# Will this change to a Trainium2 kernel pass its check?

The kernel runs 3 model parts in a row (bertl, olmo1, exaone) on the 8 cores of one Trainium2 chip. It is written with Tile and Bass and kept as a source tree under src/, which a build step joins into one file. The check builds it, runs it in the instruction-level simulator with the race detector on, and compares the outputs with a reference. The source before the change passes.

## The change

~~~diff
--- a/src/bertl/attend.py
+++ b/src/bertl/attend.py
@@ -1,6 +1,7 @@
 from src.bertl.flip import flip, target
 from src.common.base import ACT, ALU, BF, P, X
 from src.common.order import end
+from src.common.warm import fill
 UNITS = [(b, i, h) for b in range(2) for i in range(3) for h in range(2)]
 N = len(UNITS)
 def project(k, w, b, bank):
@@ -32,6 +33,7 @@
                 nc.tensor.wait_ge(out_ve.sem, 1 if u == 0 else 5)
                 nc.tensor.wait_ge(out_ac.sem, 1 if u == 0 else 3)
             e = slice(h * 64, h * 64 + 64)
+            fill(k, sbank[u % 3], 2)
             scored.up(nc.tensor.matmul(sbank[u % 3][:, 0:384], t[f"b_qt{b}"][e, i * P : (i + 1) * P], t[f"b_kt{b}"][e, :], start=True, stop=True))
         def turn(u):
             nc.tensor.wait_ge(scaled.sem, u + 1)
@@ -148,7 +150,7 @@
                 send_mix(0)
         send_mix(1)
         end(ends, made, t["b_wq"], t["b_wk"], t["b_wv"], t["b_xt0"], t["b_xt1"], *(t[f"b_x{i}"] for i in (3, 4, 5)))
-        end(ends, mixed, *(t[f"b_{n}{b}"] for n in ("qt", "kt", "v", "pT") for b in range(2)), t["ident"], t["b_p"])
+        end(ends, mixed, *(t[f"b_{n}{b}"] for n in ("qt", "kt", "v", "pT") for b in range(2)), t["ident"], t["zero"], t["b_p"])
         end(ends, out_ac, t["b_mix"], t["b_bk"], *k.bank)
         end(ends, out_ve, t["b_bq"], t["b_bv"])
         end(ends, by_ve, *k.bank)
--- a/src/bertl/loads.py
+++ b/src/bertl/loads.py
@@ -20,11 +20,11 @@
         at = pid * g.tok + (256 if n == "A" else 0)
         for q in range(g.parts):
             k.nc.sync.dma_start(out=t[f"b_xo{n}"][q * g.tok : (q + 1) * g.tok, :], in_=k.ins["bertl_x"][bass.ds(at, g.tok), q * g.width : (q + 1) * g.width])
+    vectors(k, ROWS[:3])
     k.stream.feed("b_wup", [(t["b_wup"], [(t["b_wup"][:], k.ins["bertl_w_up"][:, :].rearrange("(k p) c -> p k c", p=P))])])
     k.stream.feed("b_wdn", [(t["b_wdn"], [(t["b_wdn"][:], k.ins["bertl_w_down"][:, :].rearrange("(p j) c -> p j c", p=P))])])
-def vectors(k):
-    for r, v in ROWS:
-        for n, g in GROUPS:
-            for dst, src in spread(k.t[f"b_{r}{n}"], k.ins[f"bertl_{v}"], g):
-                k.nc.gpsimd.dma_start(out=dst, in_=src)
+def vectors(k, which):
+    k.stream.feed("b_rows", [(k.t[f"b_{r}{n}"], spread(k.t[f"b_{r}{n}"], k.ins[f"bertl_{v}"], g)) for n, g in GROUPS for r, v in which])
+def third(k):
+    vectors(k, ROWS[3:])
 
--- a/src/common/consts.py
+++ b/src/common/consts.py
@@ -11,6 +11,7 @@
     ("half", 2848, (P, 1), F32),
     ("eps5", 2880, (P, 2), F32),
     ("eps6", 2912, (P, 2), F32),
+    ("zero", 2944, (P, 1), BF),
 ]
 def table(first, last):
     return [(*row, first, last) for row in TABLE]
@@ -22,7 +23,7 @@
             nc.gpsimd.affine_select(t[name][:], t[name][:], pattern=[[-1, P]], compare_op=ALU.not_equal, fill=value, base=-s, channel_multiplier=1)
     def keep(name, pattern, op, value, base=0, mult=1):
         nc.gpsimd.affine_select(t[name][:], t[name][:], pattern=pattern, compare_op=op, fill=value, base=base, channel_multiplier=mult)
-    for name in ("ident", "causal", "swap", "mean2", "mean4", "eye16"):
+    for name in ("zero", "ident", "causal", "swap", "mean2", "mean4", "eye16"):
         fill(name, 0.0)
     fill("ones", 1.0)
     fill("own16", 1.0)
--- a/src/common/stream.py
+++ b/src/common/stream.py
@@ -10,7 +10,7 @@
             done = {}
             with self.k.tc.tile_critical(name=f"{name}{i}", done=done):
                 if gate and not i:
-                    queue.wait_ge(gate.sem, gate.past + gate.n + 1)
+                    queue.wait_ge(gate[0].sem, gate[0].past + gate[0].n + gate[1])
                 for tensor, parts in loads[i : i + RING]:
                     sem = self.sems[self.i % RING]
                     self.i += 1
--- /dev/null
+++ b/src/common/warm.py
@@ -0,0 +1,12 @@
+from src.common.base import P
+from src.common.order import end
+def fill(k, bank, n):
+    zero = k.t["zero"]
+    for _ in range(n):
+        ins = k.nc.tensor.matmul(bank[:], zero[:].to_broadcast([P, P]), zero[:].to_broadcast([P, 512]), start=True, stop=True, skip_group_check=True)
+    return ins
+def bridge(k, bank, n):
+    with k.section("warm") as ends:
+        k.pe[2].up(fill(k, k.bank[bank], n))
+        end(ends, k.pe[2], k.bank[bank], k.t["zero"])
+
--- a/src/olmo1/attend.py
+++ b/src/olmo1/attend.py
@@ -1,5 +1,6 @@
 from src.common.base import ACT, ALU, BF, P, X
 from src.common.order import end
+from src.common.warm import fill
 UNITS = [(h, i) for h in range(2) for i in range(4)]
 N = len(UNITS)
 def run(k):
@@ -19,6 +20,7 @@
             if u >= 3:
                 nc.tensor.wait_ge(exped.sem, u - 2)
             bank, m = sbank[u % 3], width(u)
+            fill(k, bank, 2)
             nc.tensor.matmul(bank[:, 0:m], t[f"o_q{h}"][:, i * P : m], t[f"o_k{h}"][:, 0:m], start=True, stop=False)
             scored.up(nc.tensor.matmul(bank[:, i * P : m], t["ident"][:], t["causal"][:], start=False, stop=True))
         def turn(u):
@@ -90,7 +92,7 @@
             if u == 6:
                 send_mix(0)
         send_mix(1)
-        end(ends, mixed, *(t[f"o_{n}{h}"] for n in "qk" for h in range(2)), t["o_v"], p, pT, t["ident"], t["causal"])
+        end(ends, mixed, *(t[f"o_{n}{h}"] for n in "qk" for h in range(2)), t["o_v"], p, pT, t["ident"], t["causal"], t["zero"])
         for h in range(2):
             end(ends, sent, t[f"o_mix{h}"], mbank[h], at=h + 1)
         end(ends, by_ve, *sbank, *tbank, sm)
--- a/src/olmo1/loads.py
+++ b/src/olmo1/loads.py
@@ -8,8 +8,8 @@
         k.stream.feed("o_cs", [(t[f"o_cs{i}"], [(t[f"o_cs{i}"][:, :, h * 64 : h * 64 + 64], src) for h in range(2)])])
     vecs = [(t["vecs"][16 * i : 16 * i + 16, :], I[n][:].rearrange("(k p) -> k p", p=P)) for i, n in enumerate(("olmo1_g_a", "exaone_g_a2", "exaone_g_m2"))]
     k.stream.feed("vecs", [(t["vecs"], vecs)])
-def projections(k):
-    k.stream.feed("o_raw", [(k.t[f"o_raw{n}"], [(k.t[f"o_raw{n}"][:], k.ins[f"olmo1_w_{n}"][:, :].rearrange("(k p) c -> p k c", p=P))]) for n in "qkv"])
+def projections(k, names):
+    k.stream.feed("o_raw", [(k.t[f"o_raw{n}"], [(k.t[f"o_raw{n}"][:], k.ins[f"olmo1_w_{n}"][:, :].rearrange("(k p) c -> p k c", p=P))]) for n in names])
 def output(k, lo, hi, gate=None):
     wo = k.ins["olmo1_w_o"]
     k.stream.feed(f"o_wo{lo}", [(k.t[f"o_wo{i}"], [(k.t[f"o_wo{i}"][:], wo[i * P : (i + 1) * P, :])]) for i in range(lo, hi)], gate=gate)
--- a/src/schedule.py
+++ b/src/schedule.py
@@ -5,6 +5,7 @@
 from src.common.base import BF
 from src.common.exchange import gather, meeting, scatter
 from src.common.first import Stores, to_first
+from src.common.warm import bridge
 from src.exaone import attend as e_attend, close as e_close, ffn as e_ffn, keys as e_keys, loads as e_loads, out as e_out
 from src.exaone import plan as e_plan, qkv as e_qkv
 from src.olmo1 import attend as o_attend, close as o_close, enter as o_enter, ffn as o_ffn, fold as o_fold, loads as o_loads, out as o_out
@@ -23,13 +24,16 @@
     t = k.t
     b_loads.first(k)
     consts.make(k.nc, t)
-    b_loads.vectors(k)
+    b_loads.second(k)
     o_loads.first(k)
-    b_loads.second(k)
-    o_loads.projections(k)
+    o_loads.projections(k, "qk")
+    b_loads.third(k)
+    o_loads.projections(k, "v")
+    bridge(k, 7, 8)
     b_flip.run(k)
     b_attend.run(k)
     o_tables.run(k)
+    bridge(k, 7, 10)
     with meeting(k, [t["b_got"]]) as m:
         scatter(m, 0, t["b_got"][:], t["b_mix"][:])
     o_fold.run(k, "q")
@@ -40,8 +44,9 @@
             gather(m, i, t[f"b_xg{n}"][:], t[f"b_x1t{n}"][:])
     o_fold.run(k, "k")
     o_fold.run(k, "v")
-    o_loads.output(k, 0, 8, gate=k.pe[0])
-    e_loads.past(k, "k")
+    bridge(k, 7, 16)
+    e_loads.past(k, "k", gate=(k.pe[0], 1))
+    o_loads.output(k, 0, 6)
     b_ffn.up(k, "A")
     with meeting(k, [t[f"b_yg{i}"] for i in range(3)]) as m:
         for i in range(2):
@@ -50,7 +55,7 @@
         b_ffn.up(k, "B")
         b_ffn.down(k, "B", 0, 8, t["b_yp2"])
         scatter(m, 2, t["b_yg2"][:], t["b_yp2"][:])
-    o_loads.hidden(k, "g", gate=k.pe[3])
+    o_loads.hidden(k, "g")
     b_close.run(k, "A", ["b_yg0", "b_yg1"])
     with meeting(k, [t["o_ng"]]) as m:
         o_enter.run(k)
@@ -58,9 +63,10 @@
     b_close.run(k, "B", ["b_yg2"])
     o_enter.residual(k)
     e_keys.run(k)
+    bridge(k, 7, 10)
 def olmo1(k):
     t = k.t
-    o_loads.output(k, 8, 16, gate=k.pe[0])
+    o_loads.output(k, 6, 16, gate=(k.pe[0], 1))
     o_loads.hidden(k, "u")
     o_qkv.run(k)
     y0 = {n: k.nc.dram_tensor(f"y0{n}", [8, 128, g.width], BF) for n, g in GROUPS}
@@ -72,12 +78,14 @@
     with meeting(k, [t["o_got0"], t["o_got1"]]) as m:
         for h in range(2):
             scatter(m, h, t[f"o_got{h}"][:], t[f"o_mix{h}"][:])
+    bridge(k, 7, 12)
     o_out.project(k)
     with meeting(k, [t["o_hgA"], t["o_hgB"]]) as m:
         for i, n in enumerate("AB"):
             o_out.norm(k, n)
             gather(m, i, t[f"o_hg{n}"][:], t[f"o_ht{n}"][:])
-    o_loads.down(k, gate=k.pe[0])
+    bridge(k, 6, 14)
+    o_loads.down(k, gate=(k.pe[0], 1))
     e_loads.attention(k)
     e_loads.past(k, "v")
     o_ffn.gate_up(k, "A", 0, 16)
~~~

## Review

The diff puts a tile zero at offset 2944 of the table in src/common/consts.py, changes the form of gate in src/common/stream.py and moves several feeds. Which lines of src/ name zero, gate or the pe semaphores, and which modules lay out the tiles?

~~~text
$ grep -rnE '"zero"|gate=|gate\[|\bpe\[|\.pe\b|def table|table\(|294[0-9]|2976|class Sem|\.past' src
src/olmo1/tables.py:5:    pe, ve = k.pe[0], k.ve[0]
src/olmo1/close.py:5:    pe, ve = k.pe[3], k.ve[3]
src/olmo1/plan.py:5:def table():
src/olmo1/enter.py:7:    ve, pe = k.ve[3], k.pe[3]
src/olmo1/ffn.py:5:    made = {"g": k.pe[0], "u": k.pe[1]}
src/olmo1/ffn.py:40:    made, by_ve, by_ac = k.pe[2], k.ve[1], k.ac[1]
src/olmo1/loads.py:13:def output(k, lo, hi, gate=None):
src/olmo1/loads.py:15:    k.stream.feed(f"o_wo{lo}", [(k.t[f"o_wo{i}"], [(k.t[f"o_wo{i}"][:], wo[i * P : (i + 1) * P, :])]) for i in range(lo, hi)], gate=gate)
src/olmo1/loads.py:16:def hidden(k, n, gate=None):
src/olmo1/loads.py:18:    k.stream.feed(f"o_w{n}", [(k.t[f"o_w{n}{i}"], [(k.t[f"o_w{n}{i}"][:], src[i * 256 : (i + 1) * 256, :].rearrange("(k p) c -> p k c", p=P))]) for i in range(8)], gate=gate)
src/olmo1/loads.py:21:def down(k, gate=None):
src/olmo1/loads.py:23:    k.stream.feed("o_wd", [(k.t[f"o_wd{j}"], [(k.t[f"o_wd{j}"][:], wd[j * P : (j + 1) * P, :])]) for j in range(8)], gate=gate)
src/olmo1/attend.py:7:    scored, flipped, mixed, _ = k.pe
src/olmo1/attend.py:51:            maxed.up(nc.vector.tensor_reduce(sm[:, u % 4, 0:1], sbank[u % 3][:, 0 : width(u)], X, ALU.max, negate=True))
src/olmo1/qkv.py:7:    made, swapped, valued, _ = k.pe
src/olmo1/out.py:6:    nc, t, made = k.nc, k.t, k.pe[0]
src/olmo1/out.py:21:    ve, pe, kept = k.ve[3], k.pe[3], k.ac[3]
src/bertl/flip.py:11:    flipped, by_ve, by_ac = k.pe[0], k.ve[0], k.ac[0]
src/bertl/close.py:7:    ve, pe = k.ve[3], k.pe[3]
src/bertl/plan.py:4:def table():
src/bertl/ffn.py:6:    made, done = k.pe[0], k.ac[0]
src/bertl/ffn.py:22:    made, by_ve, by_ac = k.pe[1], k.ve[0], k.ac[1]
src/bertl/attend.py:17:    scored, flipped, made, mixed = k.pe
src/bertl/attend.py:83:            maxed.up(nc.vector.tensor_reduce(sm[:, u % 4, 0:1], sbank[u % 3][:, 0:384], X, ALU.max, negate=True))
src/bertl/out.py:6:    nc, t, made = k.nc, k.t, k.pe[0]
src/bertl/out.py:21:    ve, pe = k.ve[3], k.pe[3]
src/schedule.py:15:    for table in (consts.table("start", "end"), b_plan.table(), o_plan.table(), e_plan.table()):
src/schedule.py:43:    o_loads.output(k, 0, 8, gate=k.pe[0])
src/schedule.py:44:    e_loads.past(k, "k")
src/schedule.py:53:    o_loads.hidden(k, "g", gate=k.pe[3])
src/schedule.py:63:    o_loads.output(k, 8, 16, gate=k.pe[0])
src/schedule.py:80:    o_loads.down(k, gate=k.pe[0])
src/schedule.py:82:    e_loads.past(k, "v")
src/common/stream.py:6:    def feed(self, name, loads, queue=None, gate=None):
src/common/stream.py:13:                    queue.wait_ge(gate.sem, gate.past + gate.n + 1)
src/common/order.py:4:        self.sem, self.n, self.past = tc.alloc_semaphore(name), 0, 0
src/common/order.py:14:        self.counts = [*self.pe, *self.ac, *self.ve, *self.po]
src/common/order.py:19:            c.past, c.n = c.past + c.n, 0
src/common/rows.py:13:    nc, t, ve, pe, po = k.nc, k.t, k.ve[3], k.pe[3], k.po[2]
src/common/rows.py:42:    nc, t, ve, pe = k.nc, k.t, k.ve[3], k.pe[3]
(56 lines in all)
~~~

The grep showed feed's gate in src/common/stream.py line 13, sections' counters in src/common/order.py and table assembly at src/schedule.py line 15, but 16 of 56 lines went unprinted, so other modules stay unlisted. Which sections run in which order in src/schedule.py, and where do the old gates stand?

~~~text
$ cat -n src/schedule.py | sed -n '1,80p'
1	from src.bertl import attend as b_attend, close as b_close, ffn as b_ffn, flip as b_flip, loads as b_loads, out as b_out
2	from src.bertl import plan as b_plan
3	from src.bertl.config import GROUPS
4	from src.common import consts
5	from src.common.base import BF
6	from src.common.exchange import gather, meeting, scatter
7	from src.common.first import Stores, to_first
8	from src.exaone import attend as e_attend, close as e_close, ffn as e_ffn, keys as e_keys, loads as e_loads, out as e_out
9	from src.exaone import plan as e_plan, qkv as e_qkv
10	from src.olmo1 import attend as o_attend, close as o_close, enter as o_enter, ffn as o_ffn, fold as o_fold, loads as o_loads, out as o_out
11	from src.olmo1 import plan as o_plan, qkv as o_qkv, tables as o_tables
12	LIFE = ["start", "b_flip", "b_qkv", "b_attend", "b_out", "b_up", "b_down", "b_close", "o_enter", "e_keys", "o_qkv", "o_attend", "o_out"]
13	LIFE += ["o_ffnA", "o_closeA", "e_qkv", "e_attend", "e_flip", "e_mix", "o_upB", "e_out", "e_norm", "e_ffn", "o_downB", "o_closeB", "e_close", "end"]
14	def place(k, arena):
15	    for table in (consts.table("start", "end"), b_plan.table(), o_plan.table(), e_plan.table()):
16	        arena.place(table, LIFE)
17	def run(k):
18	    k.stores = Stores(k)
19	    bertl(k)
20	    olmo1(k)
21	    group_b(k)
22	def bertl(k):
23	    t = k.t
24	    b_loads.first(k)
25	    consts.make(k.nc, t)
26	    b_loads.vectors(k)
27	    o_loads.first(k)
28	    b_loads.second(k)
29	    o_loads.projections(k)
30	    b_flip.run(k)
31	    b_attend.run(k)
32	    o_tables.run(k)
33	    with meeting(k, [t["b_got"]]) as m:
34	        scatter(m, 0, t["b_got"][:], t["b_mix"][:])
35	    o_fold.run(k, "q")
36	    b_out.project(k)
37	    with meeting(k, [t["b_xgA"], t["b_xgB"]]) as m:
38	        for i, (n, g) in enumerate(GROUPS):
39	            b_out.norm(k, n, g)
40	            gather(m, i, t[f"b_xg{n}"][:], t[f"b_x1t{n}"][:])
41	    o_fold.run(k, "k")
42	    o_fold.run(k, "v")
43	    o_loads.output(k, 0, 8, gate=k.pe[0])
44	    e_loads.past(k, "k")
45	    b_ffn.up(k, "A")
46	    with meeting(k, [t[f"b_yg{i}"] for i in range(3)]) as m:
47	        for i in range(2):
48	            b_ffn.down(k, "A", 4 * i, 4 * i + 4, t[f"b_yp{i}"])
49	            scatter(m, i, t[f"b_yg{i}"][:], t[f"b_yp{i}"][:])
50	        b_ffn.up(k, "B")
51	        b_ffn.down(k, "B", 0, 8, t["b_yp2"])
52	        scatter(m, 2, t["b_yg2"][:], t["b_yp2"][:])
53	    o_loads.hidden(k, "g", gate=k.pe[3])
54	    b_close.run(k, "A", ["b_yg0", "b_yg1"])
55	    with meeting(k, [t["o_ng"]]) as m:
56	        o_enter.run(k)
57	        gather(m, 0, t["o_ng"][:], t["o_nt"][:])
58	    b_close.run(k, "B", ["b_yg2"])
59	    o_enter.residual(k)
60	    e_keys.run(k)
61	def olmo1(k):
62	    t = k.t
63	    o_loads.output(k, 8, 16, gate=k.pe[0])
64	    o_loads.hidden(k, "u")
65	    o_qkv.run(k)
66	    y0 = {n: k.nc.dram_tensor(f"y0{n}", [8, 128, g.width], BF) for n, g in GROUPS}
67	    with meeting(k, list(y0.values()), "first0") as m:
68	        for i, n in enumerate("AB"):
69	            to_first(k, m, i, y0[n][:, :, :], lambda r: [(y0[n][r, :, :], t[f"b_y0{n}"][:])])
70	    o_loads.gain(k)
71	    o_attend.run(k)
72	    with meeting(k, [t["o_got0"], t["o_got1"]]) as m:
73	        for h in range(2):
74	            scatter(m, h, t[f"o_got{h}"][:], t[f"o_mix{h}"][:])
75	    o_out.project(k)
76	    with meeting(k, [t["o_hgA"], t["o_hgB"]]) as m:
77	        for i, n in enumerate("AB"):
78	            o_out.norm(k, n)
79	            gather(m, i, t[f"o_hg{n}"][:], t[f"o_ht{n}"][:])
80	    o_loads.down(k, gate=k.pe[0])
~~~

Line 15 of src/schedule.py, in the grep, joins the tables, and src/bertl/plan.py line 4 defines one of them; placement decides what the earlier and reordered loads overwrite. At which offsets and for which sections do the tiles of bertl lie?

~~~text
$ cat -n src/bertl/plan.py | sed -n '1,60p'
1	from src.bertl.config import GROUPS, ROWS
2	from src.common.arena import KB
3	from src.common.base import BF, F32, P
4	def table():
5	    rows = [(f"b_x{i}", (99 + 2 * i) * KB, (P, 1024), BF, "start", "b_flip") for i in range(6)]
6	    rows += [(f"b_xt{b}", (111 + 6 * b) * KB, (P, 8, 384), BF, "b_flip", "b_attend") for b in range(2)]
7	    rows += [(f"b_w{n}", (123 + 2 * i) * KB, (P, 8, P), BF, "start", "b_attend") for i, n in enumerate("qkv")]
8	    for b in range(2):
9	        rows += [(f"b_{n}t{b}", 129 * KB + 768 * (2 * i + b), (P, 384), BF, "b_qkv", "b_attend") for i, n in enumerate("qk")]
10	        rows += [(f"b_v{b}", 132 * KB + 768 * b, (P, 3, P), BF, "b_qkv", "b_attend")]
11	        rows += [(f"b_pT{b}", 136 * KB + 512 + 4608 * b, (P, 2, 3, 384), BF, "b_attend", "b_attend")]
12	    rows += [("b_p", 133 * KB + 512, (P, 4, 384), BF, "b_attend", "b_attend"), ("b_sm", 145 * KB + 512, (P, 4, 4), F32, "b_attend", "b_attend")]
13	    rows += [(f"b_wo{i}", (147 + 4 * i) * KB, (P, 2, 1024), BF, "start", "b_out") for i in range(4)]
14	    for i, (n, _) in enumerate(ROWS):
15	        rows += [(f"b_{n}A", (183 + i) * KB, (P, 512), BF, "start", "b_close"), (f"b_{n}B", 189 * KB + 512 * i, (P, 256), BF, "start", "b_close")]
16	    rows += [(f"b_b{n}", 192 * KB + 32 * i, (P, 4 if n == "up" else 1), F32, "start", "b_down") for i, n in enumerate(("q", "k", "up"))]
17	    rows += [("b_bv", 192 * KB + 256, (P, P), BF, "start", "b_attend")]
18	    rows += [("b_mix", 199 * KB + 512, (P, 8, 96), BF, "b_attend", "b_out"), ("b_got", 201 * KB, (P, 8, 96), BF, "b_attend", "b_out")]
19	    rows += [("b_wup", 35 * KB, (P, 8, 512), BF, "start", "b_down"), ("b_wdn", 43 * KB, (P, 4, 1024), BF, "start", "b_down")]
20	    for n, g in GROUPS:
21	        a = n == "A"
22	        size = g.width * 2
23	        rows += [
24	            (f"b_z{n}", (195 if a else 197) * KB, (P, g.width), F32, "b_out", "b_close"),
25	            (f"b_xo{n}", (198 if a else 199) * KB, (P, g.width), BF, "start", "b_out"),
26	            (f"b_xg{n}", (51 if a else 59) * KB, (P, 8, g.width), BF, "b_out", "b_down"),
27	            (f"b_hid{n}", (63 if a else 67) * KB, (P, 4, 8 * g.tok), BF, "b_up", "b_down"),
28	            (f"b_x1{n}", 93 * KB + (0 if a else 1024), (P, g.width), BF, "b_out", "b_close"),
29	            (f"b_x1t{n}", 94 * KB + (512 if a else 1536), (P, g.width), BF, "b_out", "b_up"),
30	            (f"b_st{n}", 98 * KB + (0 if a else 64), (P, 12), F32, "b_out", "b_close"),
31	            (f"b_y0{n}", 204 * KB + (0 if a else 1024), (P, g.width), BF, "b_close", "o_out"),
32	        ]
33	    rows += [(f"b_yp{i}", (69 + 4 * i) * KB, (P, 8, 256), BF, "b_down", "b_close") for i in range(3)]
34	    rows += [(f"b_yg{i}", (81 + 4 * i) * KB, (P, 8, 256), BF, "b_down", "b_close") for i in range(3)]
35	    return rows
~~~

The grep gave src/olmo1/plan.py line 5 as another of the tables; the diff moves feeds of o_wo and o_raw and takes the gate off the feed of o_wg, so their places are needed. At which offsets and for which sections do the tiles of olmo1 lie, against those of bertl?

~~~text
$ cat -n src/olmo1/plan.py | sed -n '1,60p'
1	from src.common.arena import KB
2	from src.common.base import BF, F32, P
3	def wo_life(i):
4	    return "b_qkv" if i < 3 else "b_out" if i < 12 else "b_up"
5	def table():
6	    rows = [(f"o_raw{n}", at * KB, (P, 16, 256), BF, "start", "b_up") for n, at in zip("qkv", (19, 27, 85))]
7	    rows += [("o_wf", 163 * KB, (P, 8, 768), BF, "b_out", "o_qkv"), ("o_fold", 175 * KB, (P, 4, 256), F32, "b_out", "b_up")]
8	    rows += [(f"o_cs{i}", (179 + i) * KB, (P, 4, P), BF, "start", "b_flip") for i in range(2)]
9	    rows += [("vecs", 181 * KB, (48, P), BF, "start", "b_flip"), ("cols", 205 * KB + 512, (P, 48), F32, "b_flip", "end")]
10	    rows += [("o_cst", 193 * KB, (P, 2, 512), BF, "b_flip", "o_qkv")]
11	    rows += [("o_n0", 96 * KB, (P, 512), BF, "b_close", "o_enter"), ("o_nt", 97 * KB, (P, 512), BF, "b_close", "o_enter")]
12	    rows += [("o_ng", 175 * KB, (P, 8, 512), BF, "o_enter", "o_qkv")]
13	    rows += [("o_rope", 183 * KB, (P, 4, 512), BF, "o_qkv", "o_qkv")]
14	    rows += [(f"o_{n}{h}", (187 + 2 * h + i) * KB, (P, 512), BF, "o_qkv", "o_attend") for h in range(2) for i, n in enumerate("qk")]
15	    rows += [("o_v", 191 * KB, (P, 4, 256), BF, "o_qkv", "o_attend")]
16	    rows += [("o_p", 183 * KB, (P, 4, 512), BF, "o_attend", "o_attend"), ("o_pT", 195 * KB, (P, 3, 512), BF, "o_attend", "o_attend")]
17	    rows += [(f"o_mix{h}", (198 + h) * KB, (P, 8, 64), BF, "o_attend", "o_out") for h in range(2)]
18	    rows += [(f"o_got{h}", (200 + h) * KB, (P, 8, 64), BF, "o_attend", "o_out") for h in range(2)]
19	    rows += [("o_sm", 205 * KB + 704, (P, 4, 4), F32, "o_attend", "o_attend"), ("o_st0", 205 * KB + 768, (P, 12), F32, "b_close", "o_enter")]
20	    rows += [(f"o_wo{i}", (99 + 4 * i) * KB, (P, 2048), BF, wo_life(i), "o_out") for i in range(16)]
21	    rows += [(f"o_wg{i}", (35 + 4 * i) * KB, (P, 2, 1024), BF, "b_close", "o_upB") for i in range(8)]
22	    rows += [(f"o_wu{i}", (67 + 4 * i) * KB, (P, 2, 1024), BF, "o_qkv", "o_upB") for i in range(8)]
23	    rows += [(f"o_wd{j}", (99 + 4 * j) * KB, (P, 2048), BF, "o_ffnA", "o_downB") for j in range(8)]
24	    rows += [("o_gm", 175 * KB, (P, 512), BF, "o_attend", "o_out"), ("o_hid", 131 * KB, (P, 8, 256), BF, "o_ffnA", "o_downB")]
25	    rows += [("o_u", 195 * KB, (P, 512), F32, "o_out", "o_out")]
26	    rows += [("o_sg", 163 * KB, (P, 2, 256), BF, "o_ffnA", "o_upB")]
27	    for i, n in enumerate("AB"):
28	        rows += [
29	            (f"o_yd{n}", (202 + i) * KB, (P, 512), BF, "o_enter", "o_out"),
30	            (f"o_x1{n}", (167 + 2 * i) * KB, (P, 512), F32, "o_out", "o_close" + n),
31	            (f"o_h2{n}", (171 + i) * KB, (P, 512), BF, "o_out", "o_out"),
32	            (f"o_ht{n}", (173 + i) * KB, (P, 512), BF, "o_out", "o_ffnA"),
33	            (f"o_hg{n}", (176 + 8 * i) * KB, (P, 8, 512), BF, "o_out", "o_ffnA" if n == "A" else "o_upB"),
34	            (f"o_st{n}", 205 * KB + 832 + 64 * i, (P, 12), F32, "o_out", "o_out"),
35	            (f"o_all{n}", (51 + 8 * i) * KB, (P, 8, 512), BF, "e_out", "end"),
36	            (f"o_y1{n}", (164 + i) * KB, (P, 512), BF, "o_close" + n, "end"),
37	        ]
38	    for i in range(2):
39	        rows += [(f"o_yp{i}", (135 + 4 * i) * KB, (P, 8, 256), BF, "o_ffnA", "o_closeB"), (f"o_yg{i}", (143 + 4 * i) * KB, (P, 8, 256), BF, "o_ffnA", "o_closeB")]
40	    return rows
~~~

src/bertl/plan.py and src/olmo1/plan.py gave offsets: b_wup, b_wdn and b_xg lie at 35 to 63 KB under o_wg, and o_wo overlays b_x, b_xt and b_wo. Line 13 of src/common/stream.py holds the gate; how do the lines in src/common/stream.py wait and count?

~~~text
$ grep -rnE . src/common/stream.py
1:RING = 24
2:class Stream:
3:    def __init__(self, k):
4:        self.k, self.i = k, 0
5:        self.sems = [k.tc.alloc_semaphore(f"load{i}") for i in range(RING)]
6:    def feed(self, name, loads, queue=None, gate=None):
7:        nc = self.k.nc
8:        queue = queue or nc.sync
9:        for i in range(0, len(loads), RING):
10:            done = {}
11:            with self.k.tc.tile_critical(name=f"{name}{i}", done=done):
12:                if gate and not i:
13:                    queue.wait_ge(gate.sem, gate.past + gate.n + 1)
14:                for tensor, parts in loads[i : i + RING]:
15:                    sem = self.sems[self.i % RING]
16:                    self.i += 1
17:                    for dst, src in parts:
18:                        queue.dma_start(out=dst, in_=src).then_inc(sem, 16)
19:                    done[sem, 16 * len(parts)] = [tensor[:]]
20:def spread(dst, vec, g):
21:    return [(dst[q * g.tok : (q + 1) * g.tok, :], vec[q * g.width : (q + 1) * g.width].partition_broadcast(g.tok)) for q in range(g.parts)]
~~~

Lines 12 to 19 of src/common/stream.py showed the gate as a single optional wait in front of DMAs on one queue, with ring semaphores reused every 24 loads. Following schedule lines 45 to 53: which semaphores does b_ffn count, and do its endings cover b_wup, b_wdn, b_xg and b_hidA, which the now ungated o_wg overlays?

~~~text
$ cat -n src/bertl/ffn.py | sed -n '1,60p'
1	from src.bertl.config import A, B
2	from src.common.base import ACT, P
3	from src.common.order import end
4	def up(k, name):
5	    nc, t, g = k.nc, k.t, A if name == "A" else B
6	    made, done = k.pe[0], k.ac[0]
7	    xg, hid, n = t[f"b_xg{name}"], t[f"b_hid{name}"], 8 * g.tok
8	    with k.section(f"b_up{name}") as ends:
9	        for j in range(4):
10	            bank = k.bank[j]
11	            for kt in range(8):
12	                q, b = divmod(kt, g.width // P)
13	                at = b * P + q * g.tok
14	                ins = nc.tensor.matmul(bank[:, 0:n], t["b_wup"][:, kt, j::4], xg[:, :, at : at + g.tok], start=kt == 0, stop=kt == 7)
15	            made.up(ins)
16	            nc.scalar.wait_ge(made.sem, j + 1)
17	            done.up(nc.scalar.activation(hid[:, j, :], bank[:, 0:n], ACT.Gelu_apprx_tanh, bias=t["b_bup"][:, j : j + 1], scale=1.0))
18	        end(ends, made, xg, t["b_wup"])
19	        end(ends, done, hid, t["b_bup"], *k.bank[0:4])
20	def down(k, name, lo, hi, out):
21	    nc, t, g = k.nc, k.t, A if name == "A" else B
22	    made, by_ve, by_ac = k.pe[1], k.ve[0], k.ac[1]
23	    hid, n = t[f"b_hid{name}"], 8 * g.tok
24	    to = out[:].rearrange("p s (b c) -> p s b c", c=g.tok)
25	    with k.section(f"b_down{name}{lo}") as ends:
26	        for i, c in enumerate(range(lo, hi)):
27	            bank = k.bank[4 + i % 4]
28	            if i >= 4:
29	                nc.tensor.wait_ge(*((by_ve if i % 2 else by_ac).sem, (i - 4) // 2 + 1))
30	            for j in range(4):
31	                ins = nc.tensor.matmul(bank[:, 0:n], t["b_wdn"][:, j, c * P : (c + 1) * P], hid[:, j, :], start=j == 0, stop=j == 3)
32	            made.up(ins)
33	            src = bank[:, 0:n].rearrange("p (s c) -> p s c", s=8)
34	            if i % 2:
35	                nc.vector.wait_ge(made.sem, i + 1)
36	                by_ve.up(nc.vector.tensor_copy(to[:, :, i, :], src))
37	            else:
38	                nc.scalar.wait_ge(made.sem, i + 1)
39	                by_ac.up(nc.scalar.copy(to[:, :, i, :], src))
40	        end(ends, made, t["b_wdn"], hid)
41	        end(ends, by_ve, out, *k.bank[4:8])
42	        end(ends, by_ac, out, *k.bank[4:8])
~~~

Lines 18, 40 to 42 of src/bertl/ffn.py showed that the endings name b_wup, xg, hid and b_wdn; the made waits use bare counts j + 1 and i + 1. The earlier grep put past at src/common/order.py lines 4 and 19: does section reset the counts, and what does end register, so that gate arithmetic and released tiles can be judged?

~~~text
$ cat -n src/common/order.py | sed -n '1,60p'
1	from contextlib import contextmanager
2	class Count:
3	    def __init__(self, tc, name):
4	        self.sem, self.n, self.past = tc.alloc_semaphore(name), 0, 0
5	    def up(self, ins, by=1):
6	        ins.then_inc(self.sem, by)
7	        self.n += by
8	        return self.n
9	class Kit:
10	    def __init__(self, tc, ins, outs):
11	        self.tc, self.nc, self.ins, self.outs = tc, tc.nc, ins, outs
12	        for name, n in (("pe", 4), ("ac", 4), ("ve", 5), ("po", 3)):
13	            setattr(self, name, [Count(tc, f"{name}{i}") for i in range(n)])
14	        self.counts = [*self.pe, *self.ac, *self.ve, *self.po]
15	        self.t = {}
16	    @contextmanager
17	    def section(self, name):
18	        for c in self.counts:
19	            c.past, c.n = c.past + c.n, 0
20	        ends, done = [], {}
21	        with self.tc.tile_critical(name=name, done=done):
22	            yield ends
23	            for c in self.counts:
24	                if c.n:
25	                    done[c.sem, c.n] = []
26	            for c, n, tensors in ends:
27	                done.setdefault((c.sem, n), []).extend(x[:] for x in tensors)
28	def end(ends, count, *tensors, at=None):
29	    ends.append((count, count.n if at is None else at, tensors))
30	def after(engine, count):
31	    engine.wait_ge(count.sem, count.n)
~~~

Lines 17 to 27 of src/common/order.py showed that a section folds n into past and hands each count that is not 0 to tile_critical's done, so a bridge leaves past + n of pe[0] unchanged. The hazard: fill writes 512 columns where scores wrote 384. In src/bertl/attend.py, which banks are sbank, who reads them, and do the waits in front of the fill cover those reads?

~~~text
$ cat -n src/bertl/attend.py | sed -n '6,85p'
6	def project(k, w, b, bank):
7	    for kt in range(8):
8	        ins = k.nc.tensor.matmul(bank[:, 0:384], k.t[f"b_w{w}"][:, kt, :], k.t[f"b_xt{b}"][:, kt, :], start=kt == 0, stop=kt == 7)
9	    return ins
10	def values(k, b, bank):
11	    for i in range(3):
12	        for kt in range(8):
13	            ins = k.nc.tensor.matmul(bank[:, i * P : (i + 1) * P], k.t[f"b_xt{b}"][:, kt, i * P : (i + 1) * P], k.t["b_wv"][:, kt, :], start=kt == 0, stop=kt == 7)
14	    return ins
15	def run(k):
16	    nc, t = k.nc, k.t
17	    scored, flipped, made, mixed = k.pe
18	    maxed, scaled, by_ve, out_ve, recip = k.ve
19	    exped, by_ac, out_ac, _ = k.ac
20	    sbank, tbank, mbank = [k.bank[i] for i in (2, 3, 4)], [k.bank[i] for i in (0, 7)], [k.bank[i] for i in (5, 6)]
21	    qbank, kbank = [k.bank[i] for i in (5, 6)], [k.bank[i] for i in (6, 5)]
22	    xbank = {3: k.bank[0], 4: k.bank[7], 5: k.bank[5]}
23	    sm = t["b_sm"]
24	    def evacuated(u):
25	        return (by_ve.sem, u // 2 + 1) if u % 2 else (by_ac.sem, u // 2 + 1)
26	    with k.section("b_attend") as ends:
27	        def score(u):
28	            b, i, h = UNITS[u]
29	            if u >= 3:
30	                nc.tensor.wait_ge(exped.sem, u - 2)
31	            if u in (0, 6):
32	                nc.tensor.wait_ge(out_ve.sem, 1 if u == 0 else 5)
33	                nc.tensor.wait_ge(out_ac.sem, 1 if u == 0 else 3)
34	            e = slice(h * 64, h * 64 + 64)
35	            scored.up(nc.tensor.matmul(sbank[u % 3][:, 0:384], t[f"b_qt{b}"][e, i * P : (i + 1) * P], t[f"b_kt{b}"][e, :], start=True, stop=True))
36	        def turn(u):
37	            nc.tensor.wait_ge(scaled.sem, u + 1)
38	            if u == 0:
39	                nc.tensor.wait_ge(out_ve.sem, 3)
40	            elif u == 1:
41	                nc.tensor.wait_ge(out_ac.sem, 2)
42	            else:
43	                nc.tensor.wait_ge(*evacuated(u - 2))
44	            bank = tbank[u % 2][:].bitcast(BF)
45	            for j in range(3):
46	                ins = nc.tensor.transpose(bank[:, j * P : (j + 1) * P], t["b_p"][:, u % 4, j * P : (j + 1) * P], t["ident"][:])
47	            flipped.up(ins)
48	        def mix(b):
49	            nc.tensor.wait_ge(out_ve.sem, 2 if b == 0 else 6)
50	            nc.tensor.wait_ge(*evacuated(6 * b + 4))
51	            nc.tensor.wait_ge(*evacuated(6 * b + 5))
52	            for h in range(2):
53	                e = slice(h * 64, h * 64 + 64)
54	                for j in range(3):
55	                    ins = nc.tensor.matmul(mbank[b][e, 0:384], t[f"b_v{b}"][:, j, e], t[f"b_pT{b}"][:, h, j, :], start=j == 0, stop=j == 2)
56	            mixed.up(ins)
57	        made.up(project(k, "q", 0, qbank[0]))
58	        made.up(project(k, "k", 0, kbank[0]))
59	        for u in range(3):
60	            score(u)
61	        made.up(values(k, 0, k.bank[1]))
62	        nc.tensor.wait_ge(out_ve.sem, 1)
63	        for i in (3, 4, 5):
64	            made.up(flip(k, i, xbank[i][:].bitcast(BF)))
65	        for u in range(N):
66	            turn(u)
67	            if u + 3 < N:
68	                score(u + 3)
69	            if u == 1:
70	                nc.tensor.wait_ge(out_ve.sem, 4)
71	                made.up(project(k, "q", 1, qbank[1]))
72	            if u == 2:
73	                made.up(project(k, "k", 1, kbank[1]))
74	            if u == 4:
75	                made.up(values(k, 1, k.bank[1]))
76	            if u == 8:
77	                mix(0)
78	        mix(1)
79	        def best(u):
80	            nc.vector.wait_ge(scored.sem, u + 1)
81	            if u >= 4:
82	                nc.vector.wait_ge(exped.sem, u - 3)
83	            maxed.up(nc.vector.tensor_reduce(sm[:, u % 4, 0:1], sbank[u % 3][:, 0:384], X, ALU.max, negate=True))
84	        def scale(u):
85	            p, r = t["b_p"][:, u % 4, :], sm[:, u % 4, 2:3]
~~~

Lines 20 to 35 of src/bertl/attend.py put sbank on banks 2 to 4 and from u = 3 on line 30 waits for exped of unit u - 3, before the fill of that unit; who ups exped was not shown. Ring semaphores of src/common/stream.py lines 14 to 19 still need a rule: what do lib lines on tile_critical and done say about reuse of a semaphore whose earlier load is unfinished?

~~~text
$ grep -rnE 'tile_critical|critical.*sem|done\b.*(sem|count|tensor)|sem.*(reus|still|outstanding|earlier)' lib/concourse
(library or docs, not printed)
~~~

The grep did not show the reuse rule; it pointed to lib/concourse/tile_rust.pyi line 849 for the signature. Gates in the diff are now pairs and vector loads move from gpsimd to the stream. Which src lines define past and pass gate, give sbank in the olmo1 attention and the readers of its exped, and load the bertl vectors?

~~~text
$ grep -rnE 'gate: |gate\)|gate=None|, gate=|def past|sbank, .*= |sbank = |exped\.up|ROWS|nc\.gpsimd\.dma|queue=|tbank\[.*bitcast|end\(ends, (exped|by_ve|by_ac|out_ac|recip)|assert|raise' src
src/olmo1/ffn.py:61:            end(ends, by_ve, out, *(k.bank[i] for i in range(1, n, 2)))
src/olmo1/ffn.py:62:        end(ends, by_ac, out, *(k.bank[i] for i in range(0, n, 2)))
src/olmo1/loads.py:13:def output(k, lo, hi, gate=None):
src/olmo1/loads.py:15:    k.stream.feed(f"o_wo{lo}", [(k.t[f"o_wo{i}"], [(k.t[f"o_wo{i}"][:], wo[i * P : (i + 1) * P, :])]) for i in range(lo, hi)], gate=gate)
src/olmo1/loads.py:16:def hidden(k, n, gate=None):
src/olmo1/loads.py:18:    k.stream.feed(f"o_w{n}", [(k.t[f"o_w{n}{i}"], [(k.t[f"o_w{n}{i}"][:], src[i * 256 : (i + 1) * 256, :].rearrange("(k p) c -> p k c", p=P))]) for i in range(8)], gate=gate)
src/olmo1/loads.py:21:def down(k, gate=None):
src/olmo1/loads.py:23:    k.stream.feed("o_wd", [(k.t[f"o_wd{j}"], [(k.t[f"o_wd{j}"][:], wd[j * P : (j + 1) * P, :])]) for j in range(8)], gate=gate)
src/olmo1/attend.py:10:    sbank, tbank, mbank = [k.bank[i] for i in (0, 1, 2)], [k.bank[i] for i in (3, 4)], [k.bank[i] for i in (5, 6)]
src/olmo1/attend.py:28:            bank = tbank[u % 2][:].bitcast(BF)
src/olmo1/attend.py:63:            by_ve.up(nc.vector.tensor_copy(pT[:, u % 3, 0 : width(u)], tbank[u % 2][:].bitcast(BF)[:, 0 : width(u)]))
src/olmo1/attend.py:76:            exped.up(nc.scalar.activation(p[:, u % 4, 0 : width(u)], sbank[u % 3][:, 0 : width(u)], ACT.Exp, bias=sm[:, u % 4, 0:1], scale=1.0, accum_out=sm[:, u % 4, 1:2]))
src/olmo1/attend.py:81:            by_ac.up(nc.scalar.copy(pT[:, u % 3, 0 : width(u)], tbank[u % 2][:].bitcast(BF)[:, 0 : width(u)]))
src/olmo1/attend.py:96:        end(ends, by_ve, *sbank, *tbank, sm)
src/olmo1/attend.py:97:        end(ends, by_ac, *sbank, *tbank, sm)
src/olmo1/qkv.py:12:    qbank, sbank, vbank = [k.bank[i] for i in (0, 1, 4, 5)], [k.bank[i] for i in (6, 7)], [k.bank[i] for i in (2, 3)]
src/olmo1/out.py:22:    bank, sbank, fbank = (k.bank[i] for i in BANKS[name])
src/main.py:8:ROWS = {"bertl": "w_down", "olmo1": "w_down", "exaone": "w_o w_down"}
src/main.py:11:    spec |= {f"{m}_{n}": (ALL, None) for m, s in ROWS.items() for n in s.split()}
src/bertl/flip.py:24:        end(ends, by_ve, t["b_xt0"], k.bank[0], k.bank[2])
src/bertl/flip.py:25:        end(ends, by_ac, t["b_xt0"], k.bank[1])
src/bertl/config.py:6:ROWS = (("bo", "b_o"), ("ga", "g_a"), ("ba", "b_a"), ("bd", "b_down"), ("gm", "g_m"), ("bm", "b_m"))
src/bertl/close.py:8:    bank, sbank = (k.bank[i] for i in ((0, 1) if name == "A" else (3, 4)))
src/bertl/plan.py:1:from src.bertl.config import GROUPS, ROWS
src/bertl/plan.py:14:    for i, (n, _) in enumerate(ROWS):
src/bertl/ffn.py:41:        end(ends, by_ve, out, *k.bank[4:8])
src/bertl/ffn.py:42:        end(ends, by_ac, out, *k.bank[4:8])
src/bertl/loads.py:2:from src.bertl.config import GROUPS, ROWS
src/bertl/loads.py:12:        k.nc.gpsimd.dma_start(out=t[f"b_b{n}"][:], in_=k.ins[f"bertl_b_{n}"][:].unsqueeze(1))
src/bertl/loads.py:13:    k.nc.gpsimd.dma_start(out=t["b_bv"][:], in_=k.ins["bertl_b_v"][:].partition_broadcast(P))
src/bertl/loads.py:14:    k.nc.gpsimd.dma_start(out=t["b_bup"][:], in_=k.ins["bertl_b_up"][:].rearrange("(p j) -> p j", p=P))
src/bertl/loads.py:26:    for r, v in ROWS:
src/bertl/loads.py:29:                k.nc.gpsimd.dma_start(out=dst, in_=src)
src/bertl/attend.py:20:    sbank, tbank, mbank = [k.bank[i] for i in (2, 3, 4)], [k.bank[i] for i in (0, 7)], [k.bank[i] for i in (5, 6)]
src/bertl/attend.py:44:            bank = tbank[u % 2][:].bitcast(BF)
src/bertl/attend.py:93:            by_ve.up(nc.vector.tensor_copy(t[f"b_pT{b}"][:, h, :, i * P : (i + 1) * P], tbank[u % 2][:].bitcast(BF)[:, 0:384].rearrange("p (j c) -> p j c", j=3)))
src/bertl/attend.py:124:            exped.up(nc.scalar.activation(t["b_p"][:, u % 4, :], sbank[u % 3][:, 0:384], ACT.Exp, bias=sm[:, u % 4, 0:1], scale=1.0, accum_out=sm[:, u % 4, 1:2]))
src/bertl/attend.py:128:            by_ac.up(nc.scalar.copy(t[f"b_pT{b}"][:, h, :, i * P : (i + 1) * P], tbank[u % 2][:].bitcast(BF)[:, 0:384].rearrange("p (j c) -> p j c", j=3)))
src/bertl/attend.py:152:        end(ends, out_ac, t["b_mix"], t["b_bk"], *k.bank)
src/bertl/attend.py:154:        end(ends, by_ve, *k.bank)
(53 lines in all)
~~~

Line 76 of src/olmo1/attend.py and 124 of src/bertl/attend.py up exped with the Exp that reads sbank, disjoint from tbank and mbank. The past and gate lines of exaone were unprinted. Does e_loads.past, called in the diff with a gate, accept one, where does exaone place its tiles, and which dtype have the inputs that sync now loads?

~~~text
$ grep -rnE 'def past|exaone.*gate|past_|, gate\)|self\.k\.tc|spec\b|dtype|"e_[a-z0-9{}]*".*KB|feed\(f?"e_' src
src/main.py:7:COLS = {"bertl": "w_q w_k w_v w_up", "olmo1": "w_q w_k w_v w_gate w_up", "exaone": "w_q w_k w_v w_gate w_up"}
src/main.py:9:def input_shard_spec():
src/main.py:10:    spec = {f"{m}_{n}": (None, ALL) for m, s in COLS.items() for n in s.split()}
src/main.py:11:    spec |= {f"{m}_{n}": (ALL, None) for m, s in ROWS.items() for n in s.split()}
src/main.py:12:    spec |= {f"bertl_b_{n}": (ALL,) for n in ("q", "k", "v", "up")}
src/main.py:13:    spec |= {f"exaone_{n}": (None, ALL, None, None) for n in ("k_past", "v_past")}
src/main.py:14:    return spec
src/schedule.py:121:    e_loads.tiles(k, "e_wg", "exaone_w_gate")
src/common/arena.py:11:        for name, at, shape, dtype, first, last in table:
src/common/arena.py:12:            size = (2 if dtype == BF else 4) * _product(shape[1:])
src/common/arena.py:18:            self.k.t[name] = self.k.nc.alloc_sbuf_tensor_at(name, list(shape), dtype, offset=self.base + at)
src/common/stream.py:11:            with self.k.tc.tile_critical(name=f"{name}{i}", done=done):
src/common/rows.py:44:    to = bank[:].bitcast(src.dtype)
src/exaone/plan.py:4:    rows = [(f"e_kp{i}", (19 + 4 * i) * KB, (P, 4, 8, 64), BF, "b_down", "e_keys") for i in range(4)]
src/exaone/plan.py:6:    rows += [(f"e_vp{i}", (19 + 4 * i) * KB, (P, 4, 8, 64), BF, "o_qkv", "e_mix") for i in range(4)]
src/exaone/plan.py:7:    rows += [("e_w", 151 * KB, (P, 16, 384), BF, "o_ffnA", "e_qkv"), ("e_wo", 192 * KB, (P, 2, 2048), BF, "o_ffnA", "e_out")]
src/exaone/plan.py:8:    rows += [("e_wg", 3 * KB, (P, 16, 512), BF, "e_flip", "e_ffn"), ("e_wu", 19 * KB, (P, 16, 512), BF, "o_upB", "e_ffn")]
src/exaone/plan.py:9:    rows += [("e_wd", 35 * KB, (P, 4, 2048), BF, "e_out", "e_close"), ("e_row", 67 * KB, (16, 2, P, 8), BF, "e_close", "e_close")]
src/exaone/plan.py:10:    rows += [("e_xs", 166 * KB, (P, 256), BF, "o_closeA", "e_qkv"), ("e_xg", 176 * KB, (P, 8, 256), BF, "o_closeA", "e_qkv")]
src/exaone/plan.py:11:    rows += [("e_gqk", 171 * KB, (16, 5, 64), BF, "o_closeA", "e_qkv"), ("e_cs", 171 * KB + 640, (16, 2, 32), BF, "o_closeA", "e_qkv")]
src/exaone/plan.py:12:    rows += [("e_q", 180 * KB, (16, 5, 64), F32, "e_qkv", "e_qkv"), ("e_sq", 181 * KB + 256, (16, 5, 64), F32, "e_qkv", "e_qkv")]
src/exaone/plan.py:13:    rows += [("e_qd", 182 * KB + 512, (16, 5, 2, 64), BF, "e_qkv", "e_attend"), ("e_rs", 166 * KB + 512, (16, 8), F32, "e_qkv", "e_qkv")]
src/exaone/plan.py:14:    rows += [("e_vn", 166 * KB + 544, (16, 64), BF, "e_qkv", "e_mix"), ("e_qT", 205 * KB, (P, 5, 16), BF, "e_attend", "e_attend")]
src/exaone/plan.py:15:    rows += [("e_qb", 200 * KB, (P, 16, 16, 4), BF, "e_attend", "e_attend"), ("e_p", 202 * KB, (64, 2, 4, P), BF, "e_attend", "e_flip")]
src/exaone/plan.py:16:    rows += [("e_pT", 204 * KB, (P, 8, 64), BF, "e_flip", "e_mix"), ("e_sm", 166 * KB + 672, (64, 8), F32, "e_attend", "e_attend")]
src/exaone/plan.py:17:    rows += [("e_pnm", 166 * KB + 704, (64, 16), BF, "e_attend", "e_flip"), ("e_pn", 166 * KB + 736, (16, 64), BF, "e_flip", "e_mix")]
src/exaone/plan.py:19:    rows += [("e_x1", 172 * KB, (P, 256), F32, "e_qkv", "e_close"), ("e_x1h", 173 * KB, (P, 256), BF, "e_norm", "e_close")]
src/exaone/plan.py:20:    rows += [("e_part", 173 * KB + 512, (P, 256), BF, "e_out", "e_close"), ("e_sq2", 174 * KB, (P, 256), F32, "e_out", "e_close")]
src/exaone/plan.py:21:    rows += [("e_t", 175 * KB, (P, 256), F32, "e_out", "e_close"), ("e_ss", 205 * KB + 160, (P, 2, 16), F32, "e_out", "e_close")]
src/exaone/plan.py:22:    rows += [("e_parts0", 176 * KB, (P, 8, 256), BF, "e_out", "e_norm"), ("e_parts1", 180 * KB, (P, 8, 256), BF, "e_ffn", "e_close")]
src/exaone/plan.py:23:    rows += [("e_sg", 171 * KB + 768, (P, 4, 16), BF, "e_ffn", "e_ffn"), ("e_hid", 171 * KB + 896, (P, 4, 16), BF, "e_ffn", "e_ffn")]
src/exaone/loads.py:3:def past(k, n, gate=None):
src/exaone/loads.py:5:    k.stream.feed(f"e_{n}p", [(k.t[f"e_{n}p{i}"], [(k.t[f"e_{n}p{i}"][:].rearrange("p b c e -> p b (c e)"), src[:, 4 * i : 4 * i + 4])]) for i in range(4)], gate=gate)
src/exaone/loads.py:8:    k.stream.feed("e_gqk", [(t["e_gqk"], [(t["e_gqk"][:, i, :], I["exaone_g_qn" if i < 4 else "exaone_g_kn"][:].partition_broadcast(B)) for i in range(5)])])
src/exaone/loads.py:9:    k.stream.feed("e_cs", [(t["e_cs"], [(t["e_cs"][:, i, :], I[f"exaone_{n}"][0, :].partition_broadcast(B)) for i, n in enumerate(("cos", "sin"))])])
src/exaone/loads.py:15:    k.stream.feed("e_w", [(t["e_w"], parts)])
~~~

Line 3 of src/exaone/loads.py accepts gate; e_wg starts at 3 KB, above zero at 2944; e_kp at 19 KB overlays o_raw q and k. Input dtypes were not shown. src/common/arena.py line 18 allocates by address, so at lib/concourse/tile_rust.pyi line 849: does a tile_critical wait for overlapping tensors and for a reused done semaphore?

~~~text
$ cat -n lib/concourse/tile_rust.pyi | sed -n '845,924p'
(library or docs, not printed)
~~~

Those lines gave signatures and no rule on overlapping tensors or reused done semaphores, so both stay open, as do the input dtypes of the vectors and the unread endings of sections before the bridges on banks 6 and 7.

## Verdict

1. The change adds zero matmuls (fill, bridge), moves the vector loads to the stream, makes gate a pair and removes the pe[3] gate from o_wg. 2. Heaviest risk: o_wg0 to o_wg7 fill 35 to 67 KB (src/olmo1/plan.py line 21), over b_wup, b_wdn, b_xgA, b_xgB and b_hidA (src/bertl/plan.py lines 19 to 27). Formerly the b_close gate also delayed this load. With that gate gone, the declared endings are what is left to weigh: src/bertl/ffn.py line 18 gives xg and b_wup to made, line 19 hid to done, line 40 b_wdn and hid to made, each after the last matmul of its section. The feed follows all three calls of b_ffn.down, two for A and one for B, so it is likely ordered. 3. Gates: src/common/order.py line 19 keeps past + n across a bridge, which ups only pe[2]; the pair (k.pe[0], 1) gives the old count, and for the gate on e_loads.past the up in src/bertl/ffn.py line 15 meets it. Line 3 of src/exaone/loads.py accepts gate. 4. Fills in bertl: banks 2 to 4, behind the waits of src/bertl/attend.py lines 30 to 33; line 124 ups exped after reading sbank. In olmo1, line 76 does the same on banks 0 to 2, apart from tbank and mbank. 5. zero at 2944 ends below e_wg at 3 KB. 6. Open: how Tile tracks overlap and reuses ring semaphores, the input dtypes, and endings before some bridges. These weigh less; likely the kernel passes.

Forecast: passes.

## The check

~~~text
tile_stack_bertl_olmo1_exaone.py: 39 modules, 1511 lines
Relative error of output 0 in the simulator: 3.488e-03
Relative error of output 1 in the simulator: 6.120e-03
Relative error of output 2 in the simulator: 9.058e-03
1 passed
~~~

## What the pass rests on

The check passed, which does not show why. Safety likely rests most on line 40 of src/bertl/ffn.py, where b_wdn is released on the full made count, now that o_wg has no gate. Following src/common/order.py lines 23 to 27, what do the docs say of done: is a count taken as given, and what of a tensor left out?

~~~text
$ grep -rnE 'done=|`done`|tile_critical' docs
(library or docs, not printed)
~~~

The docs grep pointed to docs/trainium-docs/programming-models/02-tile.md lines 118 to 160: values count from a section's entry, a tile under several keys needs all of them, and a left-out tensor placed at an address keeps drains. Do lines 136 to 165 say that Tile takes an early count as given, and who waits for it?

~~~text
$ cat -n docs/trainium-docs/programming-models/02-tile.md | sed -n '134,166p'
(library or docs, not printed)
~~~

Lines 153 and 154 of 02-tile.md, in substance, for a section with done=: Tile holds an instruction in it until what came before on its tensors is over, and holds code after it that depends on what the section did with a listed tile until the value given; tensors that alloc_sbuf_tensor_at puts on common bytes with differing names count as aliases, and outside sections and at section edges Tile orders accesses to them as it orders accesses that overlap within a single tensor. An early value for b_wdn would thus likely let o_wg2 and o_wg3 go too soon. Does src/common/exchange.py, imported by src/schedule.py line 6, put scatter on the sync queue ahead of o_wg, which would still order it?

~~~text
$ cat -n src/common/exchange.py | sed -n '1,60p'
1	from contextlib import contextmanager
2	from src.common.base import GROUP
3	@contextmanager
4	def meeting(k, recvs, stream=None):
5	    with k.tc.collective(replica_groups=GROUP, shared_outs=[r[:] for r in recvs], sems=len(recvs), stream=stream) as cc:
6	        yield cc
7	def scatter(cc, i, recv, send):
8	    n = cc.remote_dma_broadcast_einops(recv, send, remote_sem=cc.sems[i], rearrange="R p S f -> S p R f")
9	    cc.wait_inc(cc.sems[i], n, acquire=[recv])
10	def gather(cc, i, recv, send):
11	    n = cc.remote_dma_broadcast_einops(recv, send, remote_sem=cc.sems[i], repeat="R p f -> S p R f")
12	    cc.wait_inc(cc.sems[i], n, acquire=[recv])
13	def gather_dram(cc, i, recv, send):
14	    n = cc.remote_dma_broadcast_einops(recv, send, remote_sem=cc.sems[i], repeat="R p f -> S R p f")
15	    cc.wait_inc(cc.sems[i], n, acquire=[recv])
~~~

Lines 8 and 11 of src/common/exchange.py send with remote_dma_broadcast_einops and name no queue, so those lines did not show whether scatter stands on sync ahead of o_wg. The patch leaves each instruction in place and only hands over b_wdn at the first made count. Does the check then report a race between o_wg2 or o_wg3 and the matmuls of b_ffn.down?

The ending at src/bertl/ffn.py line 40 hands b_wdn back at made.n, after the last column. o_wg2 and o_wg3 lie on its bytes, 43 to 51 KB, and after the removal of the pe[3] gate this alias wait is likely what holds their DMAs back. With at=1 the tile counts as finished after the first column of the section b_downB0, so the DMAs may write o_wg2 while TensorE still reads b_wdn for the seven other columns. The kernel should fail with a data race.

~~~diff
--- a/src/bertl/ffn.py
+++ b/src/bertl/ffn.py
@@ -37,7 +37,8 @@
             else:
                 nc.scalar.wait_ge(made.sem, i + 1)
                 by_ac.up(nc.scalar.copy(to[:, :, i, :], src))
-        end(ends, made, t["b_wdn"], hid)
+        end(ends, made, t["b_wdn"], at=1)
+        end(ends, made, hid)
         end(ends, by_ve, out, *k.bank[4:8])
         end(ends, by_ac, out, *k.bank[4:8])
 
~~~

Likely a data race: the race detector should name the DMA that writes o_wg2 or o_wg3 at 43 to 51 KB against a matmul of b_ffn.down B that reads b_wdn; the build should still succeed.

~~~text
tile_stack_bertl_olmo1_exaone.py: 39 modules, 1512 lines
E   concourse.bass_interp.WorkerRaceCondition: Worker process crashed during simulation: 1 (exit code 1), 2 (exit code 1), 3 (exit code 1), 4 (exit code 1), 5 (exit code 1), 6 (exit code 1), 7 (exit code 1), 8 (exit code 1)
E   Worker 1 raised bass_rust.RaceCondition: Single-core race (core 0)
E   WRITE(timed_kernel/o_wg2_218) without proper synchronization with prior op READ(timed_kernel/b_wdn_150) which is PE instruction #416, but this WRITE is only synchronized with PE instructions through #415. The current op is SDMA packets on HWDGE queue of SP (qSPDynamicHW) engines 0,1,2,3,4,5,6,7,8,9,10,11,12,13,14,15 (#75 on engine 0).
E   Prior Instruction I-1415 :  PE Matmult out=[dt.float32@bank5_set:[[512, 128], [1, 256]]] in=[dt.bfloat16@timed_kernel/b_hidB_162_set:[[1024, 128], [1, 256]], dt.bfloat16@timed_kernel/b_wdn_150_set+128:[[4096, 128], [1, 128]]] start_tensor_calc=True stop_tensor_calc=False tile_size=(128, 128) tile_position=(0, 0)  layer=timed_kernel
E   Current Instruction I-1471 :  SP DMACopy wait:S[pe1]>=21 out=[dt.bfloat16@timed_kernel/o_wg2_218_set:[[2048, 128], [1024, 2], [1, 1024]]] in=[dt.bfloat16@olmo1_w_gate_set+524288:[[1024, 128], [131072, 2], [1, 1024]]] queue=qSPDynamicHW mode=Copy oob_is_err=True cce_op=AluOpType.bypass single_packet=False ant_dge_precooked=True  update:S[load21]+=16 layer=timed_kernel
E   Prior READ AP: PhysicalAccessPattern(ap=[[4096, 128], [1, 128]], offset=128, dtype=dt.bfloat16, dynamic_ap_info=None, memref='timed_kernel/b_wdn_150', memsetref='timed_kernel/b_wdn_150_set', shape_register=None, bass_ap=None)
E   Current WRITE AP: PhysicalAccessPattern(ap=[[2048, 128], [1024, 2], [1, 1024]], offset=0, dtype=dt.bfloat16, dynamic_ap_info=None, memref='timed_kernel/o_wg2_218', memsetref='timed_kernel/o_wg2_218_set', shape_register=None, bass_ap=None)
E   Shadow view of prior READ:709
E   Shadow view of current WRITE:799
E   Prior Instruction Traceback:
E     File "test_sim_stack_bertl_olmo1_exaone.py", line 1161, in test_tile_stack_bertl_olmo1_exaone
E       _rtest()
E     File "test_sim_stack_bertl_olmo1_exaone.py", line 867, in test_tile_stack_bertl_olmo1_exaone
E       _ret = tile_stack_bertl_olmo1_exaone_kernel(tc, ins, outs)
E     File "src/main.py:22, in tile_stack_bertl_olmo1_exaone_kernel
E       schedule__run(k)
E     File "src/schedule.py:20, in schedule__run
E       schedule__bertl(k)
E     File "src/schedule.py:56, in schedule__bertl
E       bertl_ffn__down(k, "B", 0, 8, t["b_yp2"])
E     File "src/bertl/ffn.py:31, in bertl_ffn__down
E       ins = nc.tensor.matmul(bank[:, 0:n], t["b_wdn"][:, j, c * common_base__P : (c + 1) * common_base__P], hid[:, j, :], start=j == 0, stop=j == 3)
E   Current Instruction Traceback:
E     File "test_sim_stack_bertl_olmo1_exaone.py", line 1161, in test_tile_stack_bertl_olmo1_exaone
E       _rtest()
E     File "test_sim_stack_bertl_olmo1_exaone.py", line 867, in test_tile_stack_bertl_olmo1_exaone
E       _ret = tile_stack_bertl_olmo1_exaone_kernel(tc, ins, outs)
E     File "src/main.py:22, in tile_stack_bertl_olmo1_exaone_kernel
E       schedule__run(k)
E     File "src/schedule.py:20, in schedule__run
E       schedule__bertl(k)
E     File "src/schedule.py:58, in schedule__bertl
E       olmo1_loads__hidden(k, "g")
E     File "src/olmo1/loads.py:18, in olmo1_loads__hidden
E       k.stream.feed(f"o_w{n}", [(k.t[f"o_w{n}{i}"], [(k.t[f"o_w{n}{i}"][:], src[i * 256 : (i + 1) * 256, :].rearrange("(k p) c -> p k c", p=common_base__P))]) for i in range(8)], gate=gate)
E     File "src/common/stream.py:18, in feed
E       queue.dma_start(out=dst, in_=src).then_inc(sem, 16)
E   caused by RuntimeError: in instruction I-1471: OpDebugInfo(OpDebugInfoData { op_name: None, tensorizer_id: None, filename: Some("tile_stack_bertl_olmo1_exaone.py"), lineno: Some(88), bass_funcname: Some("common_stream__Stream.feed"), kernel_name: Some("test_tile_stack_bertl_olmo1_exaone:timed_kernel"), 
E   (The other workers' errors are in this exception's `raised`, and on stderr.)
1 failed
~~~

## Why

The changed kernel loads o_wg without the pe[3] gate and passes. o_wg2 and o_wg3 lie on the bytes of b_wdn, 43 to 51 KB, and line 40 of src/bertl/ffn.py lists b_wdn at the full count of made, k.pe[1]. With b_wdn listed at 1 instead, the run raised RaceCondition: the DMA of o_wg2 on the SP queue waited for pe1 >= 21 and was synchronized with PE only through #415, not with matmul #416 of b_ffn.down B, which reads b_wdn for the second column. That bears out this ending for b_wdn; the runs do not isolate the other endings, the gate pairs or the fills. To carry away: with b_wdn listed at the count of its section's last column the kernel passed, and with the first column's count and no pe[3] gate on o_wg it raced.

Read before the verdict: src/schedule.py:1-80, src/bertl/plan.py:1-60, src/olmo1/plan.py:1-60, src/bertl/ffn.py:1-60, src/common/order.py:1-60, src/bertl/attend.py:6-85, lib/concourse/tile_rust.pyi:845-924.
